# Will this change to a Trainium2 kernel pass its check?

The kernel runs 4 model parts in a row (deberta, fastc, griffin, zamba) on the 8 cores of one Trainium2 chip. It is written with Tile and Bass and kept as a source tree under src/, which a build step joins into one file. The check builds it, runs it in the instruction-level simulator with the race detector on, and compares the outputs with a reference. The source before the change passes.

## The change

~~~diff
--- a/src/deberta/attend.py
+++ b/src/deberta/attend.py
@@ -8,8 +8,8 @@
 def run(g):
     d, arena = g.deberta, g.arena
     valued, scored, turned, mixed = g.sem.pe[:4]
-    raised, moved, stored, filed = g.sem.act[:4]
-    peaked, inverted, kept = g.sem.dve[:3]
+    raised, moved, stored = g.sem.act[:3]
+    peaked, inverted, kept, filed = g.sem.dve[:4]
     scaled = g.sem.pool[0]
     done = {
         (valued, 2): [d.xt[:], d.w[:]],
@@ -28,13 +28,15 @@
     with g.tc.tile_critical(name="de_attend", done=done):
         score(g, 0, scored, raised)
         score(g, 1, scored, raised)
-        value(g, valued, filed)
+        value(g, valued)
         for s in range(TILES + 3):
             if 1 <= s and s + 1 < TILES:
                 score(g, s + 1, scored, raised)
             pair = arena.pair(s % 2, 384)
             if s < TILES:
                 softmax.top(g, s, pair, d.stat, scored, peaked)
+            if s == 1:
+                file(g, valued, filed)
             if 1 <= s < TILES + 1:
                 softmax.scale(g, s - 1, d.stat, g.c.eye[:], d.diag, raised, turned, inverted, scaled)
             if 2 <= s < TILES + 2:
@@ -47,9 +49,10 @@
                 softmax.turn(g, s - 1, d.p, d.diag, P, ((4, range(0, 4), moved), (5, range(4, 6), kept)), scaled, turned)
             if s >= 5 and s % 3 == 2:
                 store(g, (s - 5) // 3, mixed, stored)
-def value(g, valued, filed):
-    pe, act, d = g.nc.tensor, g.nc.scalar, g.deberta
-    for n, (bank, tiles) in enumerate(((7, range(0, 4)), (6, range(4, 6)))):
+V_TILES = ((7, range(0, 4)), (6, range(4, 6)))
+def value(g, valued):
+    pe, d = g.nc.tensor, g.deberta
+    for bank, tiles in V_TILES:
         out = g.arena.bank(bank)[:, 0 : len(tiles) * P]
         for i in tiles:
             at = (i - tiles[0]) * P
@@ -58,8 +61,12 @@
                 if i == k == 0:
                     stream.free(g, W_QKV, last)
         last.then_inc(valued, 1)
-        act.wait_ge(valued, n + 1)
-        act.copy(d.v[:, tiles[0] : tiles[-1] + 1, :], out.rearrange("p (i m) -> p i m", m=P)).then_inc(filed, 1)
+def file(g, valued, filed):
+    dve, d = g.nc.vector, g.deberta
+    for n, (bank, tiles) in enumerate(V_TILES):
+        out = g.arena.bank(bank)[:, 0 : len(tiles) * P]
+        dve.wait_ge(valued, n + 1)
+        dve.tensor_copy(d.v[:, tiles[0] : tiles[-1] + 1, :], out.rearrange("p (i m) -> p i m", m=P)).then_inc(filed, 1)
 def lanes_of(n):
     return slice(E, 2 * E) if n >= 6 else slice(0, E)
 def score(g, n, scored, raised):
--- a/src/fastc/load.py
+++ b/src/fastc/load.py
@@ -6,6 +6,7 @@
 from src.fastc.plan import COLS, FLAT, NCOLS, TAP
 def run(g):
     f, own = g.fastc, g.c.pid * OWN
+    g.nc.gpsimd.memset(f.flat[:], 0.0)
     w = lambda n: g.ins["fastc_" + n]
     items = [(f.rows[at : at + w(n).shape[0] // P, :], w(n)[:].rearrange("(k p) -> k p", p=P)) for n, at in COLS.items()]
     items += [(f.rows[TAP : TAP + TAPS * KC, :], w("taps")[:, :].rearrange("j (k p) -> (j k) p", p=P))]
@@ -34,6 +35,6 @@
                 nc.vector.tensor_scalar(f.taps[:, j, k, :], g.c.eye[:], f.cols[:, at : at + 1], None, vectors.MULT).then_inc(tapped, 1)
 def clear(g):
     f = g.fastc
-    for t in (f.qz[:], f.u[:, :, 0:HALO], f.u[:, :, HALO + ROWS :], f.vs[OWN:P, :, :], f.pt[OWN:P, :, :, :], f.flat[:]):
+    for t in (f.qz[:], f.u[:, :, 0:HALO], f.u[:, :, HALO + ROWS :], f.vs[OWN:P, :, :], f.pt[OWN:P, :, :, :]):
         g.nc.gpsimd.memset(t, 0.0)
 
--- a/src/schedule.py
+++ b/src/schedule.py
@@ -36,13 +36,13 @@
     zamba(g)
 def deberta(g):
     de_project.run(g)
-    fc_load.clear(g)
     gr_load.clear(g)
     fc_load.run(g)
     gr_load.run(g)
     with Exchange(g.tc, de_sends.heads_outs(g)) as x:
         de_attend.run(g)
         de_sends.heads(g, x)
+    fc_load.clear(g)
     tables.fetch(g, ACT.Gelu_apprx_tanh)
     de_mix.run(g)
     stream.feed(g, 5, 11, 1)
~~~

## Review

The change moves the copies of d.v from the scalar engine to the vector engine and moves the clears of fastc later. What do the first 80 lines of src/deberta/attend.py hold: the done map and the places where filed is passed?

~~~text
$ cat -n src/deberta/attend.py | sed -n '1,80p'
1	from concourse import bass, mybir
2	from src.common import softmax, stream
3	from src.common.arena import P
4	from src.deberta.config import E, KC
5	from src.deberta.plan import B_V, W_QKV
6	ACT = mybir.ActivationFunctionType
7	TILES, GROUPS = 9, 3
8	def run(g):
9	    d, arena = g.deberta, g.arena
10	    valued, scored, turned, mixed = g.sem.pe[:4]
11	    raised, moved, stored, filed = g.sem.act[:4]
12	    peaked, inverted, kept = g.sem.dve[:3]
13	    scaled = g.sem.pool[0]
14	    done = {
15	        (valued, 2): [d.xt[:], d.w[:]],
16	        (scored, TILES): [d.qt[:], d.qb[:], d.ka[:], d.kb[:], d.far_a[:], d.far_b[:], g.c.anti[:]],
17	        (raised, TILES): arena.held(0, 2),
18	        (moved, TILES): arena.held(4),
19	        (kept, TILES): arena.held(5),
20	        (scaled, TILES): [d.stat[:], g.c.eye[:]],
21	        (turned, 2 * TILES): [d.p[:], d.diag[:]],
22	        (mixed, GROUPS): [d.v[:], d.pt[:]],
23	        (stored, GROUPS): [d.mixt[:], *arena.held(6, 7), d.cols[:]],
24	        (peaked, TILES): [],
25	        (inverted, TILES): [],
26	        (filed, 2): [d.v[:], *arena.held(6, 7)],
27	    }
28	    with g.tc.tile_critical(name="de_attend", done=done):
29	        score(g, 0, scored, raised)
30	        score(g, 1, scored, raised)
31	        value(g, valued, filed)
32	        for s in range(TILES + 3):
33	            if 1 <= s and s + 1 < TILES:
34	                score(g, s + 1, scored, raised)
35	            pair = arena.pair(s % 2, 384)
36	            if s < TILES:
37	                softmax.top(g, s, pair, d.stat, scored, peaked)
38	            if 1 <= s < TILES + 1:
39	                softmax.scale(g, s - 1, d.stat, g.c.eye[:], d.diag, raised, turned, inverted, scaled)
40	            if 2 <= s < TILES + 2:
41	                keep(g, s - 2, turned, mixed, kept, moved)
42	            if s < TILES:
43	                softmax.lift(g, s, pair, d.p, d.stat, peaked, turned, raised)
44	            if s >= 5 and s % 3 == 2:
45	                mix(g, (s - 5) // 3, kept, moved, mixed, stored, filed)
46	            if 1 <= s < TILES + 1:
47	                softmax.turn(g, s - 1, d.p, d.diag, P, ((4, range(0, 4), moved), (5, range(4, 6), kept)), scaled, turned)
48	            if s >= 5 and s % 3 == 2:
49	                store(g, (s - 5) // 3, mixed, stored)
50	def value(g, valued, filed):
51	    pe, act, d = g.nc.tensor, g.nc.scalar, g.deberta
52	    for n, (bank, tiles) in enumerate(((7, range(0, 4)), (6, range(4, 6)))):
53	        out = g.arena.bank(bank)[:, 0 : len(tiles) * P]
54	        for i in tiles:
55	            at = (i - tiles[0]) * P
56	            for k in range(KC):
57	                last = pe.matmul(out[:, at : at + P], lhsT=d.xt[:, k, i * P : (i + 1) * P], rhs=d.w[:, 2, k, :], start=k == 0, stop=k == KC - 1)
58	                if i == k == 0:
59	                    stream.free(g, W_QKV, last)
60	        last.then_inc(valued, 1)
61	        act.wait_ge(valued, n + 1)
62	        act.copy(d.v[:, tiles[0] : tiles[-1] + 1, :], out.rearrange("p (i m) -> p i m", m=P)).then_inc(filed, 1)
63	def lanes_of(n):
64	    return slice(E, 2 * E) if n >= 6 else slice(0, E)
65	def score(g, n, scored, raised):
66	    pe, d, i = g.nc.tensor, g.deberta, n % 6
67	    q, k, far = (d.qb, d.kb, d.far_b[:, 256 - P * i :]) if n >= 6 else (d.qt, d.ka, d.far_a[:, 640 - P * i :])
68	    s = g.arena.pair(n % 2, 384)
69	    if n >= 2:
70	        pe.wait_ge(raised, n - 1)
71	    for j in range(2):
72	        cols = slice(j * 384, j * 384 + 384)
73	        pe.matmul(s[:, j, :], lhsT=g.c.anti[:], rhs=far[:, cols], start=True, stop=False)
74	        last = pe.matmul(s[:, j, :], lhsT=q[:, i * P : (i + 1) * P], rhs=k[:, cols], start=False, stop=True)
75	    last.then_inc(scored, 1)
76	def keep(g, n, turned, mixed, kept, moved):
77	    d, group, at = g.deberta, n // 3, n % 3 * P
78	    out = d.pt[:, group % 2, :, at : at + P]
79	    cut = lambda bank, r: g.arena.bank(bank)[:, 0 : r * P].rearrange("p (r t) -> p r t", r=r)
80	    for engine, copy, value, to, src, sem in ((g.nc.scalar, g.nc.scalar.copy, 2 * n + 1, out[:, 0:4, :], cut(4, 4), moved),
~~~

Those lines showed filed in the done map at line 26 and passed to mix at line 45, with the vector engine's own order still hidden in softmax. Open hazards: banks 6 and 7 reused before the copy, d.v read early, a vector-engine block at s == 1, and fastc tiles uncleared or overlapped. What do keep, mix and store wait on?

~~~text
$ cat -n src/deberta/attend.py | sed -n '76,125p'
76	def keep(g, n, turned, mixed, kept, moved):
77	    d, group, at = g.deberta, n // 3, n % 3 * P
78	    out = d.pt[:, group % 2, :, at : at + P]
79	    cut = lambda bank, r: g.arena.bank(bank)[:, 0 : r * P].rearrange("p (r t) -> p r t", r=r)
80	    for engine, copy, value, to, src, sem in ((g.nc.scalar, g.nc.scalar.copy, 2 * n + 1, out[:, 0:4, :], cut(4, 4), moved),
81	                                              (g.nc.vector, g.nc.vector.tensor_copy, 2 * n + 2, out[:, 4:6, :], cut(5, 2), kept)):
82	        engine.wait_ge(turned, value)
83	        if group >= 2 and at == 0:
84	            engine.wait_ge(mixed, group - 1)
85	        copy(to, src).then_inc(sem, 1)
86	def mix(g, m, kept, moved, mixed, stored, filed):
87	    pe, d, lanes = g.nc.tensor, g.deberta, lanes_of(3 * m)
88	    pe.wait_ge(kept, 3 * m + 3)
89	    pe.wait_ge(moved, 3 * m + 3)
90	    pe.wait_ge(filed, 2)
91	    if m == 2:
92	        pe.wait_ge(stored, 1)
93	    for r in range(6):
94	        last = pe.matmul(g.arena.bank(6 + m % 2)[lanes, 0:384], lhsT=d.v[:, r, lanes], rhs=d.pt[:, m % 2, r, :], start=r == 0, stop=r == 5)
95	    last.then_inc(mixed, 1)
96	def store(g, m, mixed, stored):
97	    act, d, lanes = g.nc.scalar, g.deberta, lanes_of(3 * m)
98	    out = d.mixt[lanes, 4 + 384 * m : 388 + 384 * m] if m < 2 else d.mixt[lanes, bass.ds(g.c.pid % 2 * 384 + 4, 384)]
99	    act.wait_ge(mixed, m + 1)
100	    act.activation(out, g.arena.bank(6 + m % 2)[lanes, 0:384], ACT.Identity, bias=d.cols[lanes, B_V : B_V + 1]).then_inc(stored, 1)
~~~

The lines of attend.py seen so far do not show which engine runs each softmax step. In src/common/softmax.py, which engine does top, scale, lift and turn use, and on which counts does each wait, so that the vector engine's order around the new file call can be worked out?

~~~text
$ cat -n src/common/softmax.py | sed -n '1,70p'
1	from concourse import mybir
2	ACT, ALU, AXIS = mybir.ActivationFunctionType, mybir.AluOpType, mybir.AxisListType
3	def top(g, n, scores, stat, scored, peaked):
4	    dve = g.nc.vector
5	    dve.wait_ge(scored, n + 1)
6	    dve.tensor_reduce(stat[:, n, 0:1], scores, AXIS.XY, ALU.max, negate=True).then_inc(peaked, 1)
7	def lift(g, n, scores, p, stat, peaked, turned, raised):
8	    act = g.nc.scalar
9	    act.wait_ge(peaked, n + 1)
10	    if n >= 3:
11	        act.wait_ge(turned, 2 * (n - 2))
12	    out = p[:, n % 3, :].rearrange("p (b n) -> p b n", b=2)
13	    act.activation(out, scores, ACT.Exp, bias=stat[:, n, 0:1], accum_out=stat[:, n, 1:2]).then_inc(raised, 1)
14	def scale(g, n, stat, eye, diag, raised, turned, inverted, scaled):
15	    dve, pool = g.nc.vector, g.nc.gpsimd
16	    dve.wait_ge(raised, n + 1)
17	    dve.reciprocal(stat[:, n, 2:3], stat[:, n, 1:2]).then_inc(inverted, 1)
18	    pool.wait_ge(inverted, n + 1)
19	    if n >= 2:
20	        pool.wait_ge(turned, 2 * (n - 1))
21	    pool.tensor_scalar(diag[:, n % 2, :], eye, stat[:, n, 2:3], None, ALU.mult).then_inc(scaled, 1)
22	def turn(g, n, p, diag, width, parts, scaled, turned):
23	    pe, count = g.nc.tensor, diag.shape[2]
24	    pe.wait_ge(scaled, n + 1)
25	    for bank, blocks, free in parts:
26	        if n >= 1:
27	            pe.wait_ge(free, n)
28	        for r in blocks:
29	            out = g.arena.bank(bank)[0:width, (r - blocks[0]) * count : (r - blocks[0] + 1) * count]
30	            last = pe.matmul(out, lhsT=p[:, n % 3, r * width : (r + 1) * width], rhs=diag[:, n % 2, :], start=True, stop=True)
31	        last.then_inc(turned, 1)
~~~

The call of fc_load.clear moves past the attention block, while the memset of f.flat goes into fc_load.run ahead of it, so their place among the other calls matters. In src/schedule.py, what stands before, between and after fc_load.clear, fc_load.run, de_attend.run and de_mix.run, and where is fastc's memory opened?

~~~text
$ cat -n src/schedule.py | sed -n '1,80p'
1	from concourse import mybir
2	from src.common import stream, tables
3	from src.common.arena import BF16, WORK
4	from src.common.consts import Consts
5	from src.common.exchange import Exchange
6	from src.deberta import attend as de_attend, ffn as de_ffn, load as de_load, mix as de_mix, plan as de_plan, project as de_project, sends as de_sends
7	from src.deberta.config import OWN
8	from src.fastc import attend as fc_attend, close as fc_close, conv as fc_conv, half as fc_half, load as fc_load, plan as fc_plan, project as fc_project, sends as fc_sends
9	from src.griffin import enter as gr_enter, load as gr_load, mlp as gr_mlp, plan as gr_plan, recur as gr_recur, rows as gr_rows, sends as gr_sends
10	from src.zamba import close as za_close, enter as za_enter, load as za_load, mix as za_mix, plan as za_plan, sends as za_sends
11	ACT = mybir.ActivationFunctionType
12	def place(g):
13	    g.loads = de_plan.loads(g.ins) | fc_plan.loads(g.ins) | gr_plan.loads(g.ins)
14	    shift = lambda plan, by: {n: (at + by, *rest) for n, (at, *rest) in plan.items()}
15	    fc_at = max(de_plan.END, za_plan.END)
16	    gr_at = fc_at + fc_plan.END
17	    work = gr_at + gr_plan.END
18	    lay = lambda name, consts, at, plan: g.arena.lay(name, shift(consts, at) | shift(plan, work), WORK)
19	    g.deberta = lay("de", de_plan.CONSTS, 0, de_plan.WORK)
20	    g.fastc = lay("fc", fc_plan.CONSTS, fc_at, fc_plan.WORK)
21	    g.griffin = lay("gr", gr_plan.CONSTS, gr_at, gr_plan.WORK)
22	    g.zamba = lay("za", za_plan.CONSTS, 0, za_plan.WORK)
23	    dram = lambda name, shape: g.nc.dram_tensor(name, shape, BF16)
24	    g.y_all = [dram("y0_all", [8, OWN, 768]), dram("y1_all", [8, OWN, 512]), dram("y2_all", [512, 8, 128])]
25	def run(g):
26	    pid = g.nc.partition_id()
27	    place(g)
28	    de_load.first(g)
29	    g.c = Consts(g.nc, g.arena, pid)
30	    g.loads |= za_plan.loads(g.ins, pid)
31	    de_load.slots(g)
32	    de_load.run(g)
33	    deberta(g)
34	    fastc(g)
35	    griffin(g)
36	    zamba(g)
37	def deberta(g):
38	    de_project.run(g)
39	    fc_load.clear(g)
40	    gr_load.clear(g)
41	    fc_load.run(g)
42	    gr_load.run(g)
43	    with Exchange(g.tc, de_sends.heads_outs(g)) as x:
44	        de_attend.run(g)
45	        de_sends.heads(g, x)
46	    tables.fetch(g, ACT.Gelu_apprx_tanh)
47	    de_mix.run(g)
48	    stream.feed(g, 5, 11, 1)
49	    fc_load.prepare(g)
50	    de_ffn.run(g)
51	    stream.feed(g, 12, 14)
52	    tables.fetch(g, ACT.Silu)
53	def fastc(g):
54	    fc_half.run(g, 1)
55	    tables.fetch(g, ACT.Exp)
56	    za_load.run(g)
57	    with Exchange(g.tc, fc_sends.keys_outs(g)) as x:
58	        fc_project.keys(g)
59	        fc_sends.keys(g, x)
60	    fc_project.queries(g)
61	    with Exchange(g.tc, de_sends.rows_outs(g)) as x:
62	        fc_attend.run(g)
63	        de_sends.rows(g, x)
64	    stream.feed(g, 15, 22, 2)
65	    tables.fetch(g, ACT.Sigmoid)
66	    fc_conv.run(g)
67	    stream.feed(g, 23, 24)
68	    fc_half.run(g, 2)
69	    stream.feed(g, 25, 27)
70	def griffin(g):
71	    gr_load.prepare(g)
72	    tables.fetch(g, ACT.Gelu_apprx_tanh)
73	    with Exchange(g.tc, gr_sends.u_outs(g) + fc_sends.rows_outs(g)) as x:
74	        fc_close.run(g)
75	        gr_enter.scale(g)
76	        gr_enter.run(g)
77	        gr_sends.u_pieces(g, x)
78	        gr_enter.split(g)
79	        gr_sends.u_channels(g, x)
80	        fc_sends.rows(g, x, 6)
~~~

The change puts a memset of f.flat at the head of run and drops it from clear. In src/fastc/load.py, which tiles does run write or read, on which engines and queues, and does any of them need the zeros that clear now writes later?

~~~text
$ cat -n src/fastc/load.py | sed -n '1,45p'
1	import concourse.bass as bass
2	from src.common import stream, vectors
3	from src.common.arena import P
4	from src.common.consts import LANES
5	from src.fastc.config import HALO, KC, OWN, ROWS, TAPS
6	from src.fastc.plan import COLS, FLAT, NCOLS, TAP
7	def run(g):
8	    f, own = g.fastc, g.c.pid * OWN
9	    w = lambda n: g.ins["fastc_" + n]
10	    items = [(f.rows[at : at + w(n).shape[0] // P, :], w(n)[:].rearrange("(k p) -> k p", p=P)) for n, at in COLS.items()]
11	    items += [(f.rows[TAP : TAP + TAPS * KC, :], w("taps")[:, :].rearrange("j (k p) -> (j k) p", p=P))]
12	    items += [(f.flat[LANES[lane] : LANES[lane] + 1, :], w(n)[:].unsqueeze(0)) for n, lane in FLAT.items()]
13	    items += [(f.wide[:, i, :], w(n)[:].unsqueeze(0).partition_broadcast(P)) for i, n in enumerate(("g_out", "b_out"))]
14	    for first, n, at in (((own + 764) % 768, HALO, 0), (own, OWN, HALO), ((own + OWN) % 768, HALO, HALO + OWN)):
15	        items += [(f.turn[at : at + n, i, :], w(name)[bass.ds(first, n), :]) for i, name in enumerate(("cos", "sin"))]
16	    stream.bring(g, "fc_small", g.sem.small[8], g.nc.sync, items)
17	def prepare(g):
18	    nc, f = g.nc, g.fastc
19	    turned, (listed, tapped), doubled = g.sem.pe[0], g.sem.dve[:2], g.sem.act[0]
20	    done = {
21	        (turned, 1): [f.rows[:], g.c.eye[:]],
22	        (listed, 1): [f.cols[:], *g.arena.held(6)],
23	        (tapped, TAPS * KC + 1): [f.taps[:], f.cols[:], f.turn[:]],
24	        (doubled, 1): [f.flat[:], g.c.twice[:]],
25	    }
26	    with g.tc.tile_critical(name="fc_prepare", done=done):
27	        nc.scalar.mul(f.flat[:], f.flat[:], g.c.twice[:]).then_inc(doubled, 1)
28	        vectors.turn(g, f.rows, f.cols, NCOLS, 6, (turned, 1), listed)
29	        nc.vector.tensor_scalar(f.turn[:, 2:4, :], f.turn[:, 0:2, :], 0.125, None, vectors.MULT).then_inc(tapped, 1)
30	        nc.vector.wait_ge(listed, 1)
31	        for j in range(TAPS):
32	            for k in range(KC):
33	                at = TAP + j * KC + k
34	                nc.vector.tensor_scalar(f.taps[:, j, k, :], g.c.eye[:], f.cols[:, at : at + 1], None, vectors.MULT).then_inc(tapped, 1)
35	def clear(g):
36	    f = g.fastc
37	    for t in (f.qz[:], f.u[:, :, 0:HALO], f.u[:, :, HALO + ROWS :], f.vs[OWN:P, :, :], f.pt[OWN:P, :, :, :], f.flat[:]):
38	        g.nc.gpsimd.memset(t, 0.0)
~~~

mix waits for filed 2 before it writes bank 6 or 7, and softmax puts top and the reciprocal of scale on the vector engine, with the rest of scale on gpsimd; the vector engine would wait for valued after top 1, which needs scored 2 only. Where across src are g.sem.dve and g.sem.act taken?

~~~text
$ grep -rnE 'sem\.(dve|act|small|pool)|\bsem\b *=|semaphore|Sems?\(' src
src/main.py:22:    g.sem = Sems(tc)
src/griffin/recur.py:12:    bent, raised, rooted = g.sem.act[:3]
src/griffin/recur.py:13:    capped, squared, opened, fed, run_, mixed = g.sem.dve[:6]
src/griffin/mlp.py:9:    made, bent, met = g.sem.pe[0], g.sem.act[0], g.sem.dve[0]
src/griffin/mlp.py:30:    summed, moved, kept = g.sem.pe[1], g.sem.act[1], g.sem.dve[1]
src/griffin/mlp.py:40:            engine, copy, sem = (nc.vector, nc.vector.tensor_copy, kept) if j % 2 else (nc.scalar, nc.scalar.copy, moved)
src/griffin/mlp.py:65:    filed, written = g.sem.act[:2]
src/griffin/rows.py:13:    squared, halved, copied, filed = g.sem.act[:4]
src/griffin/rows.py:14:    added, scaled, kept, gained = g.sem.dve[:4]
src/griffin/rows.py:15:    rooted = g.sem.pool[0]
src/griffin/enter.py:11:    turned, squared, shrunk, gained, rooted = g.sem.pe[0], g.sem.act[0], *g.sem.dve[:2], g.sem.pool[0]
src/griffin/enter.py:39:    filed, sided = g.sem.act[:2]
src/griffin/enter.py:40:    edged, cut = g.sem.dve[:2]
src/griffin/enter.py:67:    r, copied = g.griffin, g.sem.dve[2]
src/griffin/load.py:24:    stream.bring(g, "gr_small", g.sem.small[2], g.nc.sync, items)
src/griffin/load.py:28:    turned, softened = g.sem.pe[0], g.sem.act[0]
src/griffin/load.py:29:    listed, tapped, halved, packed = g.sem.dve[:4]
src/deberta/project.py:12:    laid_a, keyed = g.sem.act[:2]
src/deberta/project.py:13:    laid_d, queried, listed, packed_d = g.sem.dve[:4]
src/deberta/project.py:14:    packed = g.sem.pool[0]
src/deberta/ffn.py:11:    lit = g.sem.act[0]
src/deberta/ffn.py:12:    kept, shaped = g.sem.dve[:2]
src/deberta/attend.py:11:    raised, moved, stored, filed = g.sem.act[:4]
src/deberta/attend.py:12:    peaked, inverted, kept = g.sem.dve[:3]
src/deberta/attend.py:13:    scaled = g.sem.pool[0]
src/deberta/load.py:10:        stream.bring(g, f"de_x{i}", g.sem.small[4 + i], g.nc.sync, [((d.x0, d.x1, d.x2)[i][:], view)])
src/deberta/load.py:18:    stream.bring(g, "de_rows", g.sem.small[0], nc.sync, rows)
src/deberta/load.py:19:    stream.bring(g, "de_far", g.sem.small[1], nc.sync, [(d.far_a[:], hankel(g, d.far_a, odd * 2, 0)), (d.far_b[:], hankel(g, d.far_b, 1, 384 - 384 * odd))])
src/deberta/load.py:26:    stream.bring(g, "de_small", g.sem.small[7], nc.sync, items)
src/common/stream.py:17:        landed=[tc.alloc_semaphore(f"landed{i}") for i in range(TURNS)],
src/common/stream.py:18:        freed=[tc.alloc_semaphore(f"freed{i}") for i in range(TURNS)],
src/common/stream.py:19:        calm=tc.alloc_semaphore("calm"),
src/common/sems.py:7:            setattr(self, engine, [tc.alloc_semaphore(f"{engine}{i}") for i in range(count)])
src/common/sems.py:8:        self.small = [tc.alloc_semaphore(f"small{i}") for i in range(9)]
src/common/sems.py:9:        self.norm = SimpleNamespace(**{name: tc.alloc_semaphore(name) for name in NORM})
src/fastc/close.py:7:    shaped = g.sem.dve[0]
src/fastc/project.py:12:    filed = g.sem.act[0]
src/fastc/project.py:13:    spun = g.sem.dve[0]
src/fastc/project.py:35:    filed = g.sem.act[0]
src/fastc/project.py:36:    spun, doubled = g.sem.dve[:2]
(66 lines in all)
~~~

project.py line 13 of the printed list takes packed_d from dve[3], the semaphore that filed now uses. The schedule showed four plans laid by g.arena.lay, with the WORK part of each at one shared offset. The clears touch f.qz, f.u, f.vs, f.pt and f.flat, and their offsets decide which other tiles they meet. In src/fastc/plan.py, which of these lie in CONSTS and which in WORK, and at what offsets and sizes?

~~~text
$ cat -n src/fastc/plan.py | sed -n '1,75p'
1	from src.common.arena import BF16, F32, P
2	from src.common.stream import cols, rows
3	from src.fastc.config import D, FC, HEADS, KC, OWN, ROWS, T, TAPS
4	COLS = {n: KC * i for i, n in enumerate(("g_f1", "b_f1", "g_a", "b_a", "g_c", "b_c", "g_dw", "b_dw", "g_f2", "b_f2"))}
5	TAP = 10 * KC
6	COLS |= {"b_f1up": TAP + TAPS * KC, "b_f2up": TAP + TAPS * KC + FC, "b_pw1": TAP + TAPS * KC + 2 * FC}
7	NCOLS = COLS["b_pw1"] + 2 * KC
8	FLAT = {n: i for i, n in enumerate(("b_f1down", "b_q", "b_k", "b_v", "b_f2down", "b_o", "b_pw2"))}
9	F1_UP, F1_DOWN, W_QKV, W_MID, W_PW2, F2_UP, F2_DOWN = 8, 10, 12, 13, 14, 15, 17
10	CONSTS = {
11	    "rows": (0, [P, P], BF16),
12	    "cols": (256, [P, NCOLS], F32),
13	    "flat": (736, [P, D], BF16),
14	    "wide": (1760, [P, 2, D], BF16),
15	    "turn": (3808, [ROWS, 4, 32], BF16),
16	    "taps": (4096, [P, TAPS, KC, P], BF16),
17	}
18	END = 13312
19	WORK = {
20	    "cen": (0, [ROWS, D], BF16),
21	    "ht": (1024, [P, KC, ROWS], BF16),
22	    "hid": (1856, [P, FC, ROWS], BF16),
23	    "bn": (5184, [ROWS, 1, 6], F32),
24	    "mv": (5216, [ROWS, 4], F32),
25	    "qk": (5248, [ROWS, 2, D], BF16),
26	    "by": (7296, [ROWS, 2, D], F32),
27	    "qz": (41632, [P, HEADS, ROWS], BF16),
28	    "own": (13056, [P, KC, OWN], BF16),
29	    "v": (13824, [ROWS, D], BF16),
30	    "kts": (14848, [P, 8, KC * OWN], BF16),
31	    "vs": (43296, [P, 8, D], BF16),
32	    "p": (29184, [ROWS, 3, T], BF16),
33	    "diag": (33792, [ROWS, 2, ROWS], BF16),
34	    "pt": (51488, [P, 2, 8, ROWS], BF16),
35	    "stat": (37536, [ROWS, HEADS, 4], F32),
36	    "mixt": (37664, [P, KC, ROWS], BF16),
37	    "gate": (38496, [P, KC, ROWS], F32),
38	    "u": (54816, [P, KC, ROWS + 8], BF16),
39	    "u2": (11392, [P, KC, ROWS], BF16),
40	    "t": (7296, [ROWS, D], F32),
41	    "y": (55712, [ROWS, D], BF16),
42	}
43	def loads(ins):
44	    w = lambda n: ins["fastc_w_" + n]
45	    out = {}
46	    for n, up, down in ((1, F1_UP, F1_DOWN), (2, F2_UP, F2_DOWN)):
47	        for i in range(2):
48	            out[up + i] = [(0, cols(w(f"f{n}up"), 1024 * i, 1024))]
49	            out[down + i] = [(0, rows(w(f"f{n}down"), 8 * i, 8 * i + 8))]
50	    out[W_QKV] = [(n * KC * D, rows(w(c), 0, KC)) for n, c in enumerate("qkv")]
51	    out[W_MID] = [(0, rows(w("pw1"), 0, KC)), (KC * 2 * D, rows(w("o"), 0, KC))]
52	    out[W_PW2] = [(0, rows(w("pw2"), 0, KC))]
53	    return out
~~~

The deberta tiles live across the attention block and the moved clears follow it. In src/deberta/plan.py, which tiles lie in CONSTS and which in WORK, and at what offsets, so that they can be set against the cleared tiles of fastc?

~~~text
$ cat -n src/deberta/plan.py | sed -n '1,75p'
1	from src.common.arena import BF16, F32, P
2	from src.common.stream import cols, rows, rows_inner
3	from src.deberta.config import D, E, FC, KC, ROWS, T
4	B_O, B_DOWN = 0, 1
5	B_Q, B_K, B_V, G_A, B_A, B_UP = 0, 1, 2, 3, 9, 15
6	COLS = 39
7	W_QKV, W_O, W_UP, W_DOWN = 0, 1, 2, 5
8	CONSTS = {
9	    "rows": (0, [40, P], BF16),
10	    "cols": (256, [P, 40], F32),
11	    "far_a": (416, [P, 1408], BF16),
12	    "far_b": (3232, [P, 1024], BF16),
13	    "flat": (5280, [P, D], BF16),
14	    "wide": (6816, [P, 4, D], BF16),
15	    "xr": (12960, [ROWS, D], BF16),
16	}
17	END = 14496
18	WORK = {
19	    "x0": (0, [P, 2, D], BF16),
20	    "x1": (3072, [P, 2, D], BF16),
21	    "x2": (6144, [P, 2, D], BF16),
22	    "pt": (0, [P, 2, 6, 384], BF16),
23	    "xt": (9216, [P, KC, T], BF16),
24	    "hid": (9216, [P, FC, ROWS], BF16),
25	    "hi": (14208, [ROWS, D], BF16),
26	    "lo": (15744, [ROWS, D], BF16),
27	    "w": (18432, [P, 3, KC, P], BF16),
28	    "res": (18432, [ROWS, D], F32),
29	    "qt": (23040, [P, T], BF16),
30	    "qb": (24576, [P, 384], BF16),
31	    "cen": (23040, [ROWS, D], BF16),
32	    "ka": (25344, [P, T], BF16),
33	    "x1t": (25344, [P, KC, ROWS], BF16),
34	    "v": (26880, [P, 6, P], BF16),
35	    "y": (26880, [ROWS, D], BF16),
36	    "p": (37024, [P, 3, T], BF16),
37	    "diag": (31488, [P, 2, P], BF16),
38	    "stat": (32000, [P, 9, 4], F32),
39	    "mixt": (32160, [P, 776], BF16),
40	    "mixr": (33728, [P, 8, ROWS], BF16),
41	    "bn": (35392, [ROWS, 2, 6], F32),
42	    "mv": (35456, [ROWS, 4], F32),
43	    "kb": (35488, [P, T], BF16),
44	}
45	def loads(ins):
46	    w = lambda n: ins["deberta_w_" + n]
47	    out = {W_QKV: [(n * 1152, rows_inner(w(c))) for n, c in enumerate("qkv")]}
48	    heads = w("o")[:, :].rearrange("(i h e) n -> e i h n", i=4, h=3)
49	    out[W_O] = [(j * D, heads[:, :, h, :], lane, 2 * D) for j in range(2) for h, lane in ((2 * j, 0), (1, E))]
50	    for i in range(3):
51	        out[W_UP + i] = [(0, cols(w("up"), 1024 * i, 1024))]
52	        out[W_DOWN + i] = [(0, rows(w("down"), 8 * i, 8 * i + 8))]
53	    return out
~~~

The plans put the end of de_p at 37024 + 4608 = 41632, the start of fc_qz, so deberta's own WORK tiles stop where the cleared tiles begin. The schedule also showed a griffin plan with WORK tiles at offsets from the same base. In src/griffin/plan.py, which tiles lie between offsets 41632 and the end of fc_u, where the moved clears write?

~~~text
$ cat -n src/griffin/plan.py | sed -n '1,55p'
1	from src.common.arena import BF16, F32, P
2	from src.common.stream import rows
3	from src.griffin.config import CHUNKS, CUT, D, IN, KD, KF, KI, MAIN, MINE, OWN, ROWS, SIDE_BY_SIDE, T, TAPS
4	B_R, B_I, RATE, TAIL_COLS, RATE0 = 0, 1, 2, 3, 6
5	G_A, G_M = 7, 15
6	NCOLS = 23
7	W_U, W_Y, W_GATE, W_O, W_MLP, W_DOWN = 19, 21, 23, 24, 26, 27
8	CONSTS = {
9	    "rows": (0, [P, P], BF16),
10	    "cols": (256, [P, NCOLS], F32),
11	    "half": (352, [P, 2], F32),
12	    "decay": (384, [P, 3], F32),
13	    "by_chunk": (416, [P, 2 + TAPS, CHUNKS], BF16),
14	    "bias": (544, [P, 2, CHUNKS], F32),
15	    "flat": (640, [P, SIDE_BY_SIDE + D], BF16),
16	}
17	END = 2912
18	WORK = {
19	    "hs": (0, [ROWS, IN], BF16),
20	    "ss": (1792, [ROWS, 4], F32),
21	    "x": (1856, [OWN, IN], BF16),
22	    "mixr": (2880, [P, CUT, OWN], BF16),
23	    "tail_mixr": (3776, [P, CHUNKS - CUT, OWN], BF16),
24	    "sq2": (4160, [OWN, 2, IN], F32),
25	    "xh": (8256, [OWN, 2, D], BF16),
26	    "hst": (8256, [P, 2, KI, ROWS], BF16),
27	    "u": (9920, [P, CHUNKS, ROWS], BF16),
28	    "uc0": (12000, [P, 4, MINE], BF16),
29	    "uc1": (12768, [P, 6, MINE], BF16),
30	    "u_block": (4160, [P, CUT, MINE], BF16),
31	    "u_tail": (5504, [P, CHUNKS - CUT, MINE], BF16),
32	    "side_block": (6080, [P, CUT, MINE], BF16),
33	    "side_tail": (7424, [P, CHUNKS - CUT, MINE], BF16),
34	    "ht": (12352, [P, KD, OWN], BF16),
35	    "xt": (13376, [P, KD, OWN], BF16),
36	    "act": (14848, [P, 2, 256], BF16),
37	    "hid0": (15872, [P, KF, 256], BF16),
38	    "hid1": (17408, [P, KF, 256], BF16),
39	    "us0": (15872, [P, 8, 4 * MINE], BF16),
40	    "us1": (22016, [P, 8, 6 * MINE], BF16),
41	    "hs2": (20992, [P, 8, KD * OWN], BF16),
42	    "u_own": (31232, [SIDE_BY_SIDE, 8, MINE], BF16),
43	    "tail_u": (32768, [SIDE_BY_SIDE, 8, MINE], BF16),
44	    "side_own": (34304, [SIDE_BY_SIDE, 8, MINE], BF16),
45	    "tail_side": (35840, [SIDE_BY_SIDE, 8, MINE], BF16),
46	    "mix": (37440, [P, T], BF16),
47	    "tail_mix": (38464, [SIDE_BY_SIDE, T], BF16),
48	    "th": (39488, [SIDE_BY_SIDE, T], F32),
49	    "xts": (41632, [P, 8, OWN], BF16),
50	    "taps": (43296, [P, CHUNKS, TAPS, P], BF16),
51	    "w_gate": (56736, [P, 2, CHUNKS, MAIN], BF16),
52	    "w_gate_tail": (61216, [P, CHUNKS, SIDE_BY_SIDE], BF16),
53	    "keep": (43296, [P, 2, T], F32),
54	    "gate": (47392, [P, 2, T], F32),
55	    "feed": (51488, [P, 2, T], F32),
~~~

griffin's rows, flat and w_gate_tail share no listed offset with the cleared range. fc_load.run fills single partitions of f.flat at LANES, whose readers after the zeros matter. Which lines of src read f.flat, f.qz, f.u, f.vs or f.pt, and does any stand before the new place of the clears?

~~~text
$ grep -rnE '\bf\.(flat|qz|u|vs|pt)\b|fastc\.(flat|qz|u|vs|pt)\b|LANES' src
src/griffin/recur.py:7:LANES = (BLOCK, TAIL_AT)
src/griffin/recur.py:68:    for i, lanes in enumerate(LANES):
src/griffin/recur.py:79:    for i, lanes in enumerate(LANES):
src/griffin/recur.py:83:    for i, lanes in enumerate(LANES):
src/common/consts.py:6:LANES = (0, 1, 2, 3, 4, 32, 33)
src/common/consts.py:29:        self.pick = put("pick", [P, len(LANES), P])
src/common/consts.py:33:            lane = LANES[first]
src/fastc/sends.py:3:    return [g.fastc.kts[:], g.fastc.vs[0:OWN, :, :]]
src/fastc/project.py:17:        (made, 2): [f.ht[:], w[:], f.flat[:], g.c.pick[:], *arena.held(STREAM)],
src/fastc/project.py:40:        (made, 1): [f.ht[:], w[:], f.flat[:], g.c.pick[:]],
src/fastc/project.py:43:        (filed, 2): [f.qz[:], *arena.held(5)],
src/fastc/project.py:52:            nc.scalar.copy(f.qz[lanes, i::2, :], out[lanes]).then_inc(filed, 1)
src/fastc/project.py:57:    bias = lambda: pe.matmul(out, lhsT=g.c.pick[:, FLAT["b_" + "qkv"[n]], 0:ROWS], rhs=f.flat[:], start=n != Q, stop=n == Q)
src/fastc/conv.py:20:        (swept, 1): [f.u[:], f.taps[:]],
src/fastc/conv.py:26:        (summed, 1): [f.u2[:], f.flat[:], g.c.pick[:], w_pw2[:], *arena.held(STREAM)],
src/fastc/conv.py:38:                last = nc.tensor.matmul(out, lhsT=f.u[:, k, j : j + ROWS], rhs=f.taps[:, j, k, :], start=j == 0, stop=j == TAPS - 1)
src/fastc/conv.py:51:        nc.tensor.matmul(total, lhsT=g.c.pick[:, FLAT["b_pw2"], 0:ROWS], rhs=f.flat[:], start=False, stop=True, skip_group_check=True).then_inc(summed, 1)
src/fastc/conv.py:73:        dve.scalar_tensor_tensor(f.u[:, b, HALO : HALO + ROWS], bank(0)[:, b, :], bias(0, b), f.gate[:, b, :], ALU.add, ALU.mult).then_inc(gated, 1)
src/fastc/conv.py:74:    ends = f.u[:, :, HALO : 2 * HALO]
src/fastc/attend.py:12:        (scored, HEADS): [f.qz[:], f.kts[:], g.c.ones[:]],
src/fastc/attend.py:18:        (mixed, HEADS): [f.vs[:], f.pt[:]],
src/fastc/attend.py:20:        (summed, 1): [f.mixt[:], f.flat[:], g.c.pick[:], w[:], *arena.held(STREAM)],
src/fastc/attend.py:51:        last = pe.matmul(g.arena.pair(h % 2, 384)[0:ROWS, j, :], lhsT=f.qz[:, h, :], rhs=keys, start=True, stop=True)
src/fastc/attend.py:62:        copy(f.pt[0:OWN, h % 2, 4 * i : 4 * i + 4, :], src).then_inc(sem, 1)
src/fastc/attend.py:69:        last = pe.matmul(out, lhsT=f.vs[:, r, h * E : (h + 1) * E], rhs=f.pt[:, h % 2, r, :], start=r == 0, stop=r == 7)
src/fastc/attend.py:76:    nc.tensor.matmul(total, lhsT=g.c.pick[:, FLAT["b_o"], 0:ROWS], rhs=f.flat[:], start=False, stop=False, skip_group_check=True)
src/fastc/load.py:4:from src.common.consts import LANES
src/fastc/load.py:12:    items += [(f.flat[LANES[lane] : LANES[lane] + 1, :], w(n)[:].unsqueeze(0)) for n, lane in FLAT.items()]
src/fastc/load.py:24:        (doubled, 1): [f.flat[:], g.c.twice[:]],
src/fastc/load.py:27:        nc.scalar.mul(f.flat[:], f.flat[:], g.c.twice[:]).then_inc(doubled, 1)
src/fastc/load.py:37:    for t in (f.qz[:], f.u[:, :, 0:HALO], f.u[:, :, HALO + ROWS :], f.vs[OWN:P, :, :], f.pt[OWN:P, :, :, :], f.flat[:]):
src/fastc/half.py:39:        (summed, 1): [*([g.deberta.y[:], g.c.eye2[:]] if n == 1 else []), f.hid[:], f.flat[:], g.c.pick[:], *arena.held(STREAM), *(w[:] for w in w_down)],
src/fastc/half.py:51:        pe.matmul(total, lhsT=g.c.pick[:, FLAT[f"b_f{n}down"], 0:ROWS], rhs=f.flat[:], start=False, stop=True, skip_group_check=n == 2).then_inc(summed, 1)
~~~

The grep of f.flat, f.qz, f.u, f.vs and f.pt listed no reader in src/deberta. Still open is from what count the waits on a reused dve[3] start in a later critical section. Which pages of docs state how done works in a critical section?

~~~text
$ grep -rnE 'tile_critical|done=|`done`' docs
(library or docs, not printed)
~~~

The grep pointed to the part of docs/trainium-docs/programming-models/02-tile.md on critical sections. What does this part say on when a semaphore shared by sections may be reused with done?

~~~text
$ cat -n docs/trainium-docs/programming-models/02-tile.md | sed -n '116,166p'
(library or docs, not printed)
~~~

Lines 116 to 166 showed that Tile counts a semaphore listed in done= across sections until the context closes, and that an increment of it made by the core itself is held until the count of the section before is reached. The grep of src showed conv.py and attend.py reading f.u, f.vs and f.pt, and project.py filling f.qz at line 52. Does the check of the changed kernel agree with a pass?

## Verdict

1. The change moves the two d.v copies from the scalar to the vector engine, filed from act[3] to dve[3], most fastc clears behind the first Exchange, and the f.flat memset into fc_load.run.
2. Banks 6 and 7: file waits for valued 1 (bank 7) and 2 (bank 6); mix still waits for filed 2 (attend.py line 90) before it reads d.v or writes either bank. The done map still lists d.v and both banks at filed 2.
3. Blocking: top(1) needs scored 2, and value follows score 0 and 1 on the tensor engine without waiting in its body for the vector engine. lift(0) needs peaked 1, which precedes file. No cycle appears.
4. Count: project.py takes packed_d from dve[3], the semaphore that filed now uses; by 02-tile.md line 157, for a semaphore listed in done=, Tile adds the entry count to the body's own wait_ge and holds an increment made by the core itself until the count of the section before is reached.
5. Memory: de_p ends at 37024 + 3*768*2 = 41632, where fc_qz begins; fc_u ends at 55712, below gr_w_gate_tail at 61216. The reader grep shows no deberta use of the cleared tiles.
6. f.flat: memset precedes the row DMAs of fc_small. vs clears partitions OWN on; peers write those below OWN.
7. Weighed as open, likely harmless: the collective's internals. The heaviest risk, d.v and the banks, comes out ordered.

Forecast: passes.

## The check

~~~text
tile_stack_deberta_fastc_griffin_zamba.py: 46 modules, 2368 lines
Relative error of output 0 in the simulator: 3.128e-03
Relative error of output 1 in the simulator: 4.646e-03
Relative error of output 2 in the simulator: 1.416e-02
Relative error of output 3 in the simulator: 1.454e-02
1 passed
~~~

## What the pass rests on

The check agreed: the changed kernel passed with output errors from 3.128e-03 to 1.454e-02. In mix, kept 3 comes from the vector engine behind file, so the wait for filed 2 may be covered; valued in file has no such second order. Does removing the vector engine's waits for valued make the check fail, and with which message?

In file, dve.wait_ge(valued, n + 1) guards the vector engine's reads of banks 7 and 6 against the tensor engine's value matmuls. The instruction before it, top(1), has waited only for scored 2, which score(1) raises ahead of value in the tensor engine's order. Without the wait no semaphore orders the matmul writes before the copies into d.v, so the race detector should report the PSUM bank, or the copy should read a bank whose matmuls are unfinished.

~~~diff
--- a/src/deberta/attend.py
+++ b/src/deberta/attend.py
@@ -65,7 +65,6 @@
     dve, d = g.nc.vector, g.deberta
     for n, (bank, tiles) in enumerate(V_TILES):
         out = g.arena.bank(bank)[:, 0 : len(tiles) * P]
-        dve.wait_ge(valued, n + 1)
         dve.tensor_copy(d.v[:, tiles[0] : tiles[-1] + 1, :], out.rearrange("p (i m) -> p i m", m=P)).then_inc(filed, 1)
 def lanes_of(n):
     return slice(E, 2 * E) if n >= 6 else slice(0, E)
~~~

The build should succeed and the simulator should stop in de_attend, likely with a RaceCondition between a value matmul's write and the vector engine's tensor_copy read of bank 7 or bank 6.

~~~text
tile_stack_deberta_fastc_griffin_zamba.py: 46 modules, 2367 lines
E   concourse.bass_interp.WorkerRaceCondition: Worker process crashed during simulation: 1 (exit code 1), 2 (exit code 1), 3 (exit code 1), 4 (exit code 1), 5 (exit code 1), 6 (exit code 1), 7 (exit code 1), 8 (exit code 1)
E   Worker 1 raised bass_rust.PsumBankConflict: PSUM bank conflict (core 0): DVE READ(bank7) and the earlier PE WRITE(bank7) both use PSUM bank 7, partitions 0-31, and nothing orders them: the earlier instruction is PE instruction #99 and engine DVE is only synchronized with PE instructions through #75. Two engines may not access one 2048-byte PSUM bank within the same 32-partition quadrant at the same time, reads included and whether or not their bytes overlap (here partitions 0-127 on PE and 0-127 on DVE): the bank is one single-ported RAM per partition and the hardware does not arbitrate. On trn2 the NEFF runs to completion and NRT reports TRAINIUM_NC_ERROR_TYPE_PSUM_COLLISION (NRT_EXEC_COMPLETED_WITH_ERR, code 1004), a colliding read can return corrupted data and a colliding Activation or DVE write is mostly dropped; measured for every pairing of a PE write, an Activation read or write and a DVE read or write in one block, clean across quadrants and across banks. Order the two with a semaphore wait, or put them on different banks. (neuron-cc's scheduler fences such pairs, in a pa
E   Prior Instruction I-609 :  PE Matmult wait:S[pe0]>=7 out=[dt.float32@bank7_set+384:[[512, 128], [1, 128]]] in=[dt.bfloat16@timed_kernel/de_w_152_set+2176:[[2304, 128], [1, 128]], dt.bfloat16@timed_kernel/de_xt_148_set+4224:[[4608, 128], [1, 128]]] start_tensor_calc=False stop_tensor_calc=True tile_size=(128, 128) tile_position=(0, 0)  update:S[pe0]++1 layer=timed_kernel
E   Current Instruction I-633 : DVE TensorCopy wait:S[dve3]>=2 out=[dt.bfloat16@timed_kernel/de_v_159_set:[[768, 128], [1, 512]]] in=[dt.float32@bank7_set:[[512, 128], [1, 512]]]  update:S[dve3]++1 layer=timed_kernel
E   Prior WRITE AP: PhysicalAccessPattern(ap=[[512, 128], [1, 128]], offset=384, dtype=dt.float32, dynamic_ap_info=None, memref='bank7', memsetref='bank7_set', shape_register=None, bass_ap=None)
E   Current READ AP: PhysicalAccessPattern(ap=[[512, 128], [1, 512]], offset=0, dtype=dt.float32, dynamic_ap_info=None, memref='bank7', memsetref='bank7_set', shape_register=None, bass_ap=None)
E   Prior Instruction Traceback:
E     File "test_sim_stack_deberta_fastc_griffin_zamba.py", line 1161, in test_tile_stack_deberta_fastc_griffin_zamba
E       _rtest()
E     File "test_sim_stack_deberta_fastc_griffin_zamba.py", line 867, in test_tile_stack_deberta_fastc_griffin_zamba
E       _ret = tile_stack_deberta_fastc_griffin_zamba_kernel(tc, ins, outs)
E     File "src/main.py:26, in tile_stack_deberta_fastc_griffin_zamba_kernel
E       schedule__run(g)
E     File "src/schedule.py:33, in schedule__run
E       schedule__deberta(g)
E     File "src/schedule.py:43, in schedule__deberta
E       deberta_attend__run(g)
E     File "src/deberta/attend.py:31, in deberta_attend__run
E       deberta_attend__value(g, valued)
E     File "src/deberta/attend.py:60, in deberta_attend__value
E       last = pe.matmul(out[:, at : at + common_arena__P], lhsT=d.xt[:, k, i * common_arena__P : (i + 1) * common_arena__P], rhs=d.w[:, 2, k, :], start=k == 0, stop=k == deberta_config__KC - 1)
E   Current Instruction Traceback:
E     File "test_sim_stack_deberta_fastc_griffin_zamba.py", line 1161, in test_tile_stack_deberta_fastc_griffin_zamba
E       _rtest()
E     File "test_sim_stack_deberta_fastc_griffin_zamba.py", line 867, in test_tile_stack_deberta_fastc_griffin_zamba
E       _ret = tile_stack_deberta_fastc_griffin_zamba_kernel(tc, ins, outs)
E     File "src/main.py:26, in tile_stack_deberta_fastc_griffin_zamba_kernel
E       schedule__run(g)
E     File "src/schedule.py:33, in schedule__run
E       schedule__deberta(g)
E     File "src/schedule.py:43, in schedule__deberta
E       deberta_attend__run(g)
E     File "src/deberta/attend.py:39, in deberta_attend__run
E       deberta_attend__file(g, valued, filed)
E     File "src/deberta/attend.py:68, in deberta_attend__file
E       dve.tensor_copy(d.v[:, tiles[0] : tiles[-1] + 1, :], out.rearrange("p (i m) -> p i m", m=common_arena__P)).then_inc(filed, 1)
E   (The other workers' errors are in this exception's `raised`, and on stderr.)
1 failed
~~~

## Why

In src/deberta/attend.py, `file` makes the vector engine wait for `valued` 1 before it copies bank 7 into `d.v`, and for `valued` 2 before bank 6; the changed kernel passed. With both waits removed, worker 1 raised PsumBankConflict: the vector engine's read of bank 7 was ordered only behind tensor-engine instructions through #75, while the value matmul writing that bank was #99. The message names bank 7 alone, so bank 6 is not isolated. Nor do the runs isolate `mix`'s wait for `filed` 2, the move of `filed` to `dve[3]`, the moved fastc clears or the memset of `f.flat`.

Before the change and in the version that passed, the engine copying banks 7 and 6 into `d.v` first waited for `valued`; with those waits taken from the vector engine, the run failed at bank 7.

Read before the verdict: src/deberta/attend.py:1-80, src/deberta/attend.py:76-125, src/common/softmax.py:1-70, src/schedule.py:1-80, src/fastc/load.py:1-45, src/fastc/plan.py:1-75, src/deberta/plan.py:1-75, src/griffin/plan.py:1-55, docs/trainium-docs/programming-models/02-tile.md:116-166.
